# Will this change to a Trainium2 kernel pass its check?

The kernel runs 3 model parts in a row (tinyllama, hgrn, minicpm2) on the 8 cores of one Trainium2 chip. It is written with Tile and Bass and kept as a source tree under src/, which a build step joins into one file. The check builds it, runs it in the instruction-level simulator with the race detector on, and compares the outputs with a reference. The source before the change passes.

## The change

~~~diff
--- a/src/hgrn/plan.py
+++ b/src/hgrn/plan.py
@@ -15,7 +15,7 @@
     ("xg2_allT", 768, "upA", "tail"), ("xg2_allD", 3328, "qkv3", "proj3"),
     ("row4", 512, "gatesB", "proj3", 4), ("hid2", 1024, "gatesB", "up3", 4),
     ("part2", 4096, "tail", "up3", 3), ("part2T", 768, "tail", "up3"),
-    ("recv2A", 4096, "upA", "up3"), ("recv2T", 768, "upA", "qkv3"), ("recv2B", 4096, "qkv3", "up3"), ("recv2D", 3328, "qkv3", "up3"),
+    ("recv2A", 4096, "qkv3", "up3"), ("recv2T", 768, "upA", "qkv3"), ("recv2B", 4096, "qkv3", "up3"), ("recv2D", 3328, "qkv3", "up3"),
     ("y1", 1536, "proj2", "fin3"), ("x3", 100, "proj2", "up3"), ("x3_all", 832, "upA", "qkv3"),
 ]
 def rows_192(name):
--- a/src/minicpm2/plan.py
+++ b/src/minicpm2/plan.py
@@ -27,11 +27,11 @@
     w = ins["minicpm2_w_down"].rearrange("(k p) n -> p k n", p=120)
     return [(t[:, k, at : at + 512], w[:, k, at : at + 512]) for k in range(4) for at in range(0, 1536, 512)]
 LOADS = [
-    Load("k_past", "tail", "qkv3", _past("minicpm2_k_past")),
-    Load("wq3", "tail", "qkv3", by_ktiles(KT, 320, 4, lambda ins: [(at, ins["minicpm2_w_" + x]) for at, x in ((0, "q"), (192, "k"), (256, "v"))])),
+    Load("k_past", "gatesB", "tail", _past("minicpm2_k_past")),
+    Load("wq3", "gatesB", "qkv3", by_ktiles(KT, 320, 4, lambda ins: [(at, ins["minicpm2_w_" + x]) for at, x in ((0, "q"), (192, "k"), (256, "v"))])),
     Load("v_past", "tail", "mix", _past("minicpm2_v_past")),
     Load("wp3", "tail", "proj3", rows_192("minicpm2_w_o_own")),
-    Load("wgu3", "scores", "up3", by_ktiles(KT, 960, 1, lambda ins: [(0, ins["minicpm2_w_gate"]), (480, ins["minicpm2_w_up"])])),
+    Load("wgu3", "qkv3", "up3", by_ktiles(KT, 960, 1, lambda ins: [(0, ins["minicpm2_w_gate"]), (480, ins["minicpm2_w_up"])])),
     Load("wd3", "mix", "up3", [([120, 4, 1536], _down)]),
 ]
 EXCHANGES = {
--- a/src/schedule.py
+++ b/src/schedule.py
@@ -15,9 +15,9 @@
     ("mixA", "mixB", "xg1A", "xg1 sums A", "mixC", "xg1B", "xg1 sums B", "xg1C", "xg1 sums C"),
     (
         "part1A", "y0A", "y0 sums A", "part1B", "part1C", "y0B", "y0 sums B", "zA", "y0C", "y0 sums C", "zB", "xg2A",
-        "xg2 sums A", "zT", "xg2T", "xg2 sums T", "xg2B", "xg2 sums B", "zD", "part2A", "part2T", "x3",
+        "xg2 sums A", "zT", "xg2T", "xg2 sums T", "xg2B", "xg2 sums B", "zD", "part2T", "x3",
     ),
-    ("xg2D", "xg2 sums D", "part2B", "m", "x4", "part2D", "y2"),
+    ("xg2D", "xg2 sums D", "part2B", "m", "x4", "part2D", "part2A", "y2"),
 )
 UP, DOWN = (6, 0, 1, 2), (3, 4, 5)
 ORDERED = {getattr(mybir.EngineType, e) for e in ("PE", "Activation", "DVE", "Pool", "SP")}
@@ -35,8 +35,7 @@
         with tc.manual_schedule(engines=ORDERED):
             start(cx)
             tinyllama(cx)
-            hgrn(cx)
-            minicpm2(cx)
+            minicpm2(cx, hgrn(cx))
             cx.exchange.finish()
 def start(cx):
     consts.warm(cx)
@@ -84,15 +83,19 @@
     go(mlp1.down(cx, A, DOWN))
     some(scale, 1)
     up, summed = mlp1.up(cx, C, UP, scale), finish1.reduce(cx, A, 3)
-    for unit in range(3):
+    for piece in range(3):
         last = some(up, 1)
-        p2.finish_gates(cx, 2 * unit)
-        p2.finish_gates(cx, 2 * unit + 1)
+        p2.finish_gates(cx, piece)
     cx.stream.hold(last)
+    some(summed, 1)
+    p2.finish_gates(cx, 3)
     go(summed)
 def hgrn(cx):
     cx.stream.feed("wgu2_rest", "wd2")
-    go(mlp1.down(cx, B, DOWN), mlp1.down(cx, C, DOWN))
+    go(mlp1.down(cx, B, DOWN))
+    for piece in (4, 5):
+        p2.finish_gates(cx, piece)
+    go(mlp1.down(cx, C, DOWN))
     gated, summed = gates.run(cx, A, (6, 0, 1, 2, 4)), finish1.reduce(cx, B, 5)
     some(gated, 2)
     some(summed, 1)
@@ -100,7 +103,10 @@
     stored = finish1.store(cx, A, (3, 5))
     some(stored, 2)
     go(finish1.reduce(cx, C, 3))
-    go(gates.run(cx, B, (6, 0, 1, 2, 4)), scan.run(cx, B, [B]))
+    gated = gates.run(cx, B, (6, 0, 1, 2, 4))
+    cx.stream.hold(some(gated, 1))
+    cx.stream.feed("wq3", "k_past")
+    go(gated, scan.run(cx, B, [B]))
     a, sent, up = project2.run(cx, A, A, 3), scan.run(cx, C, [TAIL, BODY]), mlp2.up(cx, A, (3, 4), mlp2.row(cx, A))
     some(a, 2)
     gated = gates.run(cx, C, (5, 6, 0, 1, 2))
@@ -109,36 +115,44 @@
     some(sent, 1)
     qkv3.prepare(cx)
     go(stored, finish1.store(cx, B, (3, 5)))
-    stored = finish1.store(cx, C, (5, 6))
+    some(up, 2)
+    projected, turning = project2.run(cx, TAIL, C, 6), cache.turn(cx, (0, 1, 2, 5))
+    cx.stream.hold(some(projected, 1))
+    cx.stream.feed("v_past", "wp3")
+    go(projected, up, project2.run(cx, B, B, 5), sent)
+    few, scale = mlp2.few(cx, TAIL, (0, 1)), mlp2.row(cx, B)
+    some(few, 1)
+    some(turning, 2)
+    go(few)
+    some(scale, 1)
+    up, stored = mlp2.up(cx, B, (3, 4), scale), finish1.store(cx, C, (0, 1))
+    some(turning, 2)
     some(stored, 2)
     some(up, 2)
-    go(project2.run(cx, TAIL, C, 6), stored)
-    go(up, project2.run(cx, B, B, 5), sent, mlp2.down(cx, A, (2, 3, 4)))
-    few, scale, turning = mlp2.few(cx, TAIL, (0, 1)), mlp2.row(cx, B), cache.turn(cx, (0, 1, 2, 3))
-    cx.stream.hold(some(few, 1))
-    cx.stream.feed("wq3", "k_past", "v_past", "wp3")
-    go(few)
-    some(scale, 1)
-    go(mlp2.up(cx, B, (4, 5), scale), finish2.reduce(cx, TAIL, TAIL, 6), turning)
-def minicpm2(cx):
+    go(finish2.reduce(cx, TAIL, TAIL, 6), turning, stored)
+    return up
+def minicpm2(cx, b):
     asking, scored, mixed = qkv3.run(cx), scores.run(cx), mix.run(cx)
     cx.stream.hold(some(asking, 1))
+    cx.stream.feed("wgu3")
     go(project2.run(cx, BODY, C, 6), asking)
-    cx.stream.feed("wgu3")
     some(scored, 1)
-    go(mlp2.down(cx, B, (4, 5, 6)), scored)
+    go(b, scored)
     cx.stream.feed("wd3")
-    go(mixed)
+    go(mlp2.down(cx, B, (4, 5, 7)), mixed)
     scale = mlp2.row(cx, BODY)
     some(scale, 1)
     go(mlp2.up(cx, BODY, (2, 3), scale))
-    go(project3.run(cx), mlp2.down(cx, BODY, (4, 5, 6)))
-    go(finish2.reduce(cx, A, A, 1), finish2.reduce(cx, B, B, 2))
+    go(project3.run(cx), mlp2.down(cx, BODY, (4, 5, 6)), mlp2.down(cx, A, (4, 5, 6)))
     raised = mlp3.up(cx)
     some(raised, 12)
-    finish2.turn(cx, A, 1)
+    go(finish2.reduce(cx, B, B, 2))
     finish2.turn(cx, B, 3)
-    go(raised, mlp3.down(cx), finish2.reduce(cx, BODY, BODY, 2))
+    go(raised, mlp3.down(cx), finish2.reduce(cx, BODY, BODY, 2), finish2.reduce(cx, A, A, 1))
     finish2.turn(cx, C, 3)
-    go(finish3.run(cx))
+    finish2.turn(cx, A, 4)
+    last = finish3.run(cx)
+    some(last, 1)
+    matmul.keep_warm(cx, 10240, 5)
+    go(last)
 
~~~

## Review

The diff moves loads, reorders exchanges in src/schedule.py and calls finish_gates with pieces 1 to 5 in new places. This look, which follows from those names, asks where finish_gates and keep_warm are defined and used, where hold, feed and turn are defined, and where recv2A and part2A appear across src.

~~~text
$ grep -rnE 'finish_gates|keep_warm|def (hold|feed|turn|reduce|store|few|row|some|go|up|down)\b|recv2|part2A|k_past|wq3' src
src/minicpm2/config.py:11:    "minicpm2_k_past": (None, EIGHT, None, None),
src/minicpm2/mlp.py:5:def up(cx):
src/minicpm2/mlp.py:21:def down(cx):
src/minicpm2/plan.py:30:    Load("k_past", "tail", "qkv3", _past("minicpm2_k_past")),
src/minicpm2/plan.py:31:    Load("wq3", "tail", "qkv3", by_ktiles(KT, 320, 4, lambda ins: [(at, ins["minicpm2_w_" + x]) for at, x in ((0, "q"), (192, "k"), (256, "v"))])),
src/minicpm2/cache.py:5:def turn(cx, ring):
src/minicpm2/cache.py:11:            blocks = [(k * 128, past(cx, "k_past", 2 * j + two, k)) for k in range(BLOCKS)]
src/minicpm2/qkv.py:29:        last = nc.tensor.matmul(ps[:], lhsT=h[:, k // 2, k % 2, :], rhs=cx.stream.ktile("wq3", k), start=k == 0, stop=k == KT - 1)
src/schedule.py:18:        "xg2 sums A", "zT", "xg2T", "xg2 sums T", "xg2B", "xg2 sums B", "zD", "part2A", "part2T", "x3",
src/schedule.py:55:    matmul.keep_warm(cx, 7168, 4)
src/schedule.py:89:        p2.finish_gates(cx, 2 * unit)
src/schedule.py:90:        p2.finish_gates(cx, 2 * unit + 1)
src/schedule.py:119:    cx.stream.feed("wq3", "k_past", "v_past", "wp3")
src/common/stream.py:21:    def feed(self, *names, count=None):
src/common/stream.py:26:    def hold(self, instruction):
src/common/weave.py:5:def some(stage, units):
src/common/vectors.py:27:def turn(cx):
src/common/matmul.py:9:def keep_warm(cx, columns, bank):
src/common/exchange.py:45:    def hold(self, instruction):
src/tinyllama/inputs.py:28:def turn(cx, t):
src/tinyllama/mlp.py:9:def row(cx, chunk):
src/tinyllama/mlp.py:36:def up(cx, chunk, ring, scale=()):
src/tinyllama/mlp.py:49:def down(cx, chunk, ring):
src/tinyllama/finish.py:4:def reduce(cx, chunk, bank):
src/tinyllama/finish.py:14:def store(cx, chunk, ring):
src/hgrn/mlp.py:4:def row(cx, whole, on_pool=True):
src/hgrn/mlp.py:6:def up(cx, part, ring, scale=()):
src/hgrn/mlp.py:22:def down(cx, part, ring):
src/hgrn/mlp.py:35:    recv = cx["recv2" + part.name]
src/hgrn/mlp.py:37:def few(cx, part, banks):
src/hgrn/plan.py:18:    ("recv2A", 4096, "upA", "up3"), ("recv2T", 768, "upA", "qkv3"), ("recv2B", 4096, "qkv3", "up3"), ("recv2D", 3328, "qkv3", "up3"),
src/hgrn/plan.py:37:def finish_gates(cx, piece):
src/hgrn/plan.py:47:        "part2": [("recv2", c.name, [128, 8, 2 * c.n], BF16)],
src/hgrn/finish.py:4:def reduce(cx, part, whole, bank):
src/hgrn/finish.py:7:    residual.reduce_received(cx, cx["recv2" + part.name], old, y[:, :, part.lo : part.lo + part.n], (bank,))
src/hgrn/finish.py:18:def turn(cx, chunk, bank):
~~~

The grep answered where these names are defined: finish_gates in src/hgrn/plan.py:37, cache.turn in src/minicpm2/cache.py:5, keep_warm in src/common/matmul.py:9, feed and hold in src/common/stream.py. This look asks what schedule is in force: the existing order of src/schedule.py on lines 70 to 145, with hgrn, minicpm2 and what comes just before them, since the diff reorders them.

~~~text
$ cat -n src/schedule.py | sed -n '70,145p'
70	    some(scale, 1)
71	    some(up, 3)
72	    go(scale)
73	    scale = mlp1.row(cx, B)
74	    some(up, 2)
75	    some(scale, 1)
76	    some(up, 2)
77	    go(scale, up)
78	    up, scale = mlp1.up(cx, B, UP), mlp1.row(cx, C)
79	    some(up, 1)
80	    some(c, 3)
81	    some(up, 1)
82	    go(c, up)
83	    cx.stream.feed("wgu2")
84	    go(mlp1.down(cx, A, DOWN))
85	    some(scale, 1)
86	    up, summed = mlp1.up(cx, C, UP, scale), finish1.reduce(cx, A, 3)
87	    for unit in range(3):
88	        last = some(up, 1)
89	        p2.finish_gates(cx, 2 * unit)
90	        p2.finish_gates(cx, 2 * unit + 1)
91	    cx.stream.hold(last)
92	    go(summed)
93	def hgrn(cx):
94	    cx.stream.feed("wgu2_rest", "wd2")
95	    go(mlp1.down(cx, B, DOWN), mlp1.down(cx, C, DOWN))
96	    gated, summed = gates.run(cx, A, (6, 0, 1, 2, 4)), finish1.reduce(cx, B, 5)
97	    some(gated, 2)
98	    some(summed, 1)
99	    go(gated, summed, scan.run(cx, A, [A]))
100	    stored = finish1.store(cx, A, (3, 5))
101	    some(stored, 2)
102	    go(finish1.reduce(cx, C, 3))
103	    go(gates.run(cx, B, (6, 0, 1, 2, 4)), scan.run(cx, B, [B]))
104	    a, sent, up = project2.run(cx, A, A, 3), scan.run(cx, C, [TAIL, BODY]), mlp2.up(cx, A, (3, 4), mlp2.row(cx, A))
105	    some(a, 2)
106	    gated = gates.run(cx, C, (5, 6, 0, 1, 2))
107	    some(gated, 2)
108	    go(a, gated)
109	    some(sent, 1)
110	    qkv3.prepare(cx)
111	    go(stored, finish1.store(cx, B, (3, 5)))
112	    stored = finish1.store(cx, C, (5, 6))
113	    some(stored, 2)
114	    some(up, 2)
115	    go(project2.run(cx, TAIL, C, 6), stored)
116	    go(up, project2.run(cx, B, B, 5), sent, mlp2.down(cx, A, (2, 3, 4)))
117	    few, scale, turning = mlp2.few(cx, TAIL, (0, 1)), mlp2.row(cx, B), cache.turn(cx, (0, 1, 2, 3))
118	    cx.stream.hold(some(few, 1))
119	    cx.stream.feed("wq3", "k_past", "v_past", "wp3")
120	    go(few)
121	    some(scale, 1)
122	    go(mlp2.up(cx, B, (4, 5), scale), finish2.reduce(cx, TAIL, TAIL, 6), turning)
123	def minicpm2(cx):
124	    asking, scored, mixed = qkv3.run(cx), scores.run(cx), mix.run(cx)
125	    cx.stream.hold(some(asking, 1))
126	    go(project2.run(cx, BODY, C, 6), asking)
127	    cx.stream.feed("wgu3")
128	    some(scored, 1)
129	    go(mlp2.down(cx, B, (4, 5, 6)), scored)
130	    cx.stream.feed("wd3")
131	    go(mixed)
132	    scale = mlp2.row(cx, BODY)
133	    some(scale, 1)
134	    go(mlp2.up(cx, BODY, (2, 3), scale))
135	    go(project3.run(cx), mlp2.down(cx, BODY, (4, 5, 6)))
136	    go(finish2.reduce(cx, A, A, 1), finish2.reduce(cx, B, B, 2))
137	    raised = mlp3.up(cx)
138	    some(raised, 12)
139	    finish2.turn(cx, A, 1)
140	    finish2.turn(cx, B, 3)
141	    go(raised, mlp3.down(cx), finish2.reduce(cx, BODY, BODY, 2))
142	    finish2.turn(cx, C, 3)
143	    go(finish3.run(cx))
~~~

The lines showed the old feed of wq3 and k_past at src/schedule.py:119 and the old end of hgrn at line 122, but not how phase names like tail or gatesB bound memory. Since the diff rewrites these phase bounds in src/minicpm2/plan.py, this look asks what sizes and phases its tiles carry and what the plan's first lines are.

~~~text
$ cat -n src/minicpm2/plan.py | sed -n '1,60p'
1	from src.common.ctx import BF16
2	from src.common.stream import Load, by_ktiles
3	from src.hgrn.plan import rows_192
4	from src.minicpm2.config import BLOCKS, KT, PAIRS, SEQS
5	BUFFERS = [
6	    ("kT3", PAIRS * 642 * 2, "tail", "scores"),
7	    ("h3", KT * 24 * 2, "qkv3", "qkv3"), ("flat3", 1280, "qkv3", "qkv3"), ("angles3", 128, "proj2", "qkv3"),
8	    ("rot3", 1024, "qkv3", "qkv3", 3), ("turned3", 512, "qkv3", "qkv3"), ("new_v", 128, "proj2", "mix"),
9	    ("qz", 1880, "proj2", "scores"), ("own3", 48, "proj2", "mix"), ("spread3", 48, "mix", "mix"),
10	    ("p3", 1284, "scores", "mix"), ("pT3", 720, "mix", "mix"), ("p_new", 144, "proj2", "mix"),
11	    ("m4", 768, "mix", "mix"), ("mA", 48, "mix", "fin3"), ("mB", 48, "mix", "fin3"),
12	    ("m_full", 384, "qkv3", "proj3"), ("m_half", 448, "qkv3", "proj3"),
13	    ("xn3", 192, "proj3", "proj3"), ("sq3", 96, "proj3", "proj3"), ("x4", 100, "proj2", "fin3"), ("x4_all", 832, "qkv3", "fin3"),
14	    ("h4", KT * 24 * 2, "up3", "up3"), ("side3", 960, "up3", "up3"), ("hid3", 960, "up3", "up3"), ("hidT3", 192, "up3", "up3"),
15	    ("part3", 768, "up3", "fin3"), ("y2", 768, "fin3", "fin3"), ("recv3", 6144, "qkv3", "fin3"), ("landing", 12288, "qkv3", "fin3"), ("y1_own", 1536, "mix", "fin3"),
16	]
17	STEP = 3
18	def _past(name):
19	    def piece(b):
20	        def fill(ins, t):
21	            return [(t[:], ins[name].rearrange("b h (p k) e -> p (b h) (k e)", k=BLOCKS)[:, b : b + STEP])]
22	        return [128, STEP, BLOCKS * 64], fill
23	    return [piece(b) for b in range(0, SEQS, STEP)]
24	def past(cx, name, b, k):
25	    return cx.stream.arrived[name][b // STEP][:, b % STEP, k * 64 : k * 64 + 64]
26	def _down(ins, t):
27	    w = ins["minicpm2_w_down"].rearrange("(k p) n -> p k n", p=120)
28	    return [(t[:, k, at : at + 512], w[:, k, at : at + 512]) for k in range(4) for at in range(0, 1536, 512)]
29	LOADS = [
30	    Load("k_past", "tail", "qkv3", _past("minicpm2_k_past")),
31	    Load("wq3", "tail", "qkv3", by_ktiles(KT, 320, 4, lambda ins: [(at, ins["minicpm2_w_" + x]) for at, x in ((0, "q"), (192, "k"), (256, "v"))])),
32	    Load("v_past", "tail", "mix", _past("minicpm2_v_past")),
33	    Load("wp3", "tail", "proj3", rows_192("minicpm2_w_o_own")),
34	    Load("wgu3", "scores", "up3", by_ktiles(KT, 960, 1, lambda ins: [(0, ins["minicpm2_w_gate"]), (480, ins["minicpm2_w_up"])])),
35	    Load("wd3", "mix", "up3", [([120, 4, 1536], _down)]),
36	]
37	EXCHANGES = {
38	    "m": [("m_full", "", [128, 8, SEQS], BF16), ("m_half", "", [128, 9, SEQS], BF16)],
39	    "x4": [("x4_all", "", [128, 8, 50], BF16)],
40	    "y2": [("recv3", "", [128, 8, 384], BF16), ("landing", "", [128, 8, 768], BF16)],
41	}
~~~

The lines gave k_past the life tail to qkv3 and kT3 tail to scores, but did not show how the names place memory. The diff moves part2A to the third exchange group and recv2A to start at qkv3, so peers write there. This look asks what the hold in src/common/exchange.py, line 45, guards and when a peer may write.

~~~text
$ cat -n src/common/exchange.py | sed -n '1,80p'
1	from concourse import mybir
2	from concourse.replica_groups import get_cc_xor_peer_info
3	from src.common.ctx import F32
4	GROUPS = [list(range(8))]
5	ARMS = 256
6	FROM_ALL = "recv3"
7	SLOTS = 64
8	LOOSE = 6
9	ROWS = "R p f -> S p R f"
10	class Exchange:
11	    def __init__(self, cx, groups):
12	        self.cx, self.groups, self.at, self.todo, self.unread = cx, groups, -1, [], {}
13	        self._open_next()
14	    def _open_next(self):
15	        self.at += 1
16	        if self.at == len(self.groups):
17	            return
18	        cx, group = self.cx, self.groups[self.at]
19	        self.todo = [name for name, _ in group]
20	        self._settle()
21	        landing = [self._landing(*tile) for _, tiles in group for tile in tiles]
22	        slots = SLOTS if self.at == 0 else 2 * len(group)
23	        self.opening = cx.tc.collective(replica_groups=GROUPS, shared_outs=landing, sems=slots, stream=f"group{self.at % 2}")
24	        self.cc = self.opening.__enter__()
25	        self.free = list(self.cc.sems)
26	    def _landing(self, buffer, chunk, shape, dtype):
27	        tile = self.cx.tile(buffer, shape, dtype, chunk)
28	        if buffer == FROM_ALL:
29	            self.cx.nc.gpsimd.memset(tile[:], 0.0)
30	        return tile[:]
31	    def _sent(self, name):
32	        assert self.todo.pop(0) == name, name
33	        if not self.todo:
34	            self.opening.__exit__(None, None, None)
35	            self._open_next()
36	    def _settle(self, loose=LOOSE):
37	        self.free_sources(*list(self.unread)[: max(len(self.unread) - loose, 0)])
38	    def free_sources(self, *names):
39	        for name in names:
40	            if name in self.unread:
41	                cc, slot, count, sources = self.unread.pop(name)
42	                cc.wait_inc(slot, count, acquire_for_writing=sources, block_collective=True)
43	    def finish(self):
44	        self._settle(0)
45	    def hold(self, instruction):
46	        cx = self.cx
47	        gate = cx.nc.gpsimd.memset(cx.tile("tiny", [1, 1], F32)[:], 0.0)
48	        how = mybir.DependencyInfo(mybir.DependencyClass.Sync, mybir.DependencyReason.DATA)
49	        cx.tc.add_manual_dep(gate.ins, instruction.ins.name, how, reason="one exchange after the other")
50	    def send(self, name, parts, form="repeat"):
51	        assert self.todo[0] == name, (self.todo, name)
52	        self._settle()
53	        cc, arrived, read = self.cc, self.free.pop(), self.free.pop()
54	        total = 0
55	        for dst, src, pattern in parts:
56	            total += cc.remote_dma_broadcast_einops(dst, src, remote_sem=arrived, local_sem=read, **{form: pattern})
57	        cc.wait_inc(arrived, total, acquire=[dst for dst, _, _ in parts])
58	        count = len(parts) * self.cx.nc.gpsimd.remote_dma_broadcast_local_sem_inc
59	        self.unread[name] = (cc, read, count, [src for _, src, _ in parts])
60	        self._sent(name)
61	    def send_192(self, name, full, half, sent_full, sent_half):
62	        self.send(name, [(full, sent_full, ROWS), (half[0:64, 1:9], sent_half, ROWS), (half[64:128, 0:8], sent_half, ROWS)])
63	    def send_words(self, name, dst, src):
64	        self.send(name, [(dst[:].bitcast(F32), src[:].bitcast(F32), ROWS)])
65	    def send_to_rank0(self, name, parts):
66	        assert self.todo[0] == name, (self.todo, name)
67	        cx, cc, arrived = self.cx, self.cc, [self.free.pop() for _ in parts]
68	        for arm in cx.tc.SwitchCoreId([mybir.EngineType.Pool], n=ARMS):
69	            rank = arm.logical % 8
70	            peer = _route(arm, rank, 0)
71	            for (dst, slot, src), slots in zip(parts, arrived):
72	                for to, what in zip(slot(rank), src):
73	                    cc.remote_dma(to, what, remote_sem=slots, pid=peer.peer_pid, routing_id=peer.peer_routing_id, dma_engine_mask=peer.peer_dma_mask)
74	            if rank == 0:
75	                for (dst, slot, src), slots in zip(parts, arrived):
76	                    engines = len(src) * sum(bin(_route(arm, r, 0).peer_dma_mask).count("1") for r in range(8))
77	                    cc.wait_inc(slots, engines, acquire=[dst])
78	        self._sent(name)
79	def _route(arm, sender, receiver):
80	    return get_cc_xor_peer_info(arm.logical - arm.logical % 8 + sender, sender ^ receiver, node_id_4=arm.node_id_4)
~~~

The feed and hold names of the diff are defined in src/common/stream.py at lines 21 and 26 by the first grep. This look asks how a Load's first and last phase place its memory, what order the stream issues its pieces in, and what hold makes them wait for.

~~~text
$ cat -n src/common/stream.py | sed -n '1,80p'
1	from concourse import mybir
2	from src.common.ctx import BF16
3	RING = 6
4	class Load:
5	    def __init__(self, name, first, last, pieces, aside=False):
6	        self.name, self.first, self.last, self.pieces, self.aside = name, first, last, pieces, aside
7	    def buffers(self):
8	        out = []
9	        for i, (shape, *_) in enumerate(self.pieces):
10	            size = 2
11	            for n in shape[1:]:
12	                size *= n
13	            out.append((f"{self.name}.{i}", size, self.first, self.last))
14	        return out
15	class Stream:
16	    def __init__(self, cx, loads):
17	        self.cx, self.turn, self.gate, self.depth = cx, 0, None, RING
18	        self.loads = {load.name: load for load in loads}
19	        self.arrived = {load.name: [] for load in loads}
20	        self.ring = [cx.tc.alloc_semaphore(f"weights{i}") for i in range(RING)]
21	    def feed(self, *names, count=None):
22	        for name in names:
23	            todo = self.loads[name].pieces[len(self.arrived[name]) :]
24	            for shape, fill, *prepare in todo[:count]:
25	                self._start(name, shape, fill, *prepare)
26	    def hold(self, instruction):
27	        self.gate = instruction
28	    def _start(self, name, shape, fill, prepare=None):
29	        cx, aside = self.cx, self.loads[name].aside
30	        if aside:
31	            semaphore, queue = cx.tc.alloc_semaphore(f"aside {name}{len(self.arrived[name])}"), cx.nc.scalar
32	        else:
33	            semaphore, queue = self.ring[self.turn % self.depth], cx.nc.sync
34	            self.turn += 1
35	        tile = cx.tile(f"{name}.{len(self.arrived[name])}", shape, BF16)
36	        parts = fill(cx.ins, tile)
37	        if prepare is not None:
38	            prepare(cx.nc, tile)
39	        with cx.tc.tile_critical(name="load", done={(semaphore, 16 * len(parts)): [tile]}):
40	            section = cx.tc.active_crit_inst
41	            for dst, src in parts:
42	                queue.dma_start(out=dst, in_=src).then_inc(semaphore, 16)
43	        if self.gate is not None and not aside:
44	            how = mybir.DependencyInfo(mybir.DependencyClass.Sync, mybir.DependencyReason.DATA)
45	            cx.tc.add_manual_dep(section, self.gate.ins.name, how, reason="weights held for an exchange")
46	            self.gate = None
47	        self.arrived[name].append(tile)
48	    def ktile(self, name, k, *more):
49	        for tile in [tile for load in (name, *more) for tile in self.arrived[load]]:
50	            if k < tile.shape[1]:
51	                return tile[:, k, :]
52	            k -= tile.shape[1]
53	        raise IndexError((name, k))
54	def by_columns(w, width=512):
55	    return [(at, w[:, at : at + width]) for at in range(0, w.shape[1], width)]
56	def by_ktiles(count, columns, chunk, parts):
57	    def piece(k, n):
58	        def fill(ins, t):
59	            out = []
60	            for at, src in parts(ins):
61	                src = src.rearrange("(kt p) n -> p kt n", p=128)[:, k : k + n]
62	                out.append((t[:, :, at : at + src.shape[2]], src))
63	            return out
64	        return [128, n, columns], fill
65	    return [piece(k, min(chunk, count - k)) for k in range(0, count, chunk)]
~~~

The exchange lines showed that the next group's landing tiles are allocated when a group's last send is made (lines 31 to 35), and stream lines 28 to 47 that a feed allocates its tile at once. Neither showed placement. The diff moves finish1.store of C after the first turning units, so this look asks which tiles src/tinyllama/finish.py reads in store.

~~~text
$ cat -n src/tinyllama/finish.py | sed -n '1,30p'
1	from concourse import mybir
2	from src.common import residual, transpose
3	from src.common.ctx import ACT, BF16
4	def reduce(cx, chunk, bank):
5	    nc, n = cx.nc, chunk.n
6	    y = cx.tile("y0", [128, 2, n], BF16, chunk.name)
7	    residual.reduce_received(cx, cx["recv1" + chunk.name], cx["xn1" + chunk.name][:], y[:], (bank,))
8	    residual.gather(cx, chunk, y, "y0")
9	    sq = cx.tile("sq", [128, 2, n], BF16, "y0" + chunk.name)
10	    nc.scalar.activation(out=sq[:], in_=y[:], func=ACT.Square)
11	    yield
12	    residual.send_sums(cx, chunk, "y0")
13	    yield
14	def store(cx, chunk, ring):
15	    nc, every = cx.nc, cx["y0_all" + chunk.name]
16	    rows = cx.tile("y0_rows", [128, 2, 8, 128], BF16)
17	    for half, copy in enumerate((nc.vector.tensor_copy, nc.scalar.copy)):
18	        ps = cx.bank([128, 8, 128], BF16, ring)
19	        for i in range(8):
20	            transpose.to_bank(cx, ps[:, i, :], [(0, every[:, 4 * half + i // 2, (i % 2) * 128 : (i % 2) * 128 + 128])])
21	        copy(rows[:, half], ps[:])
22	        yield
23	    for arm in cx.tc.SwitchCoreId([mybir.EngineType.SP], n=128):
24	        if arm.logical % 8 == 0:
25	            nc.sync.dma_start(out=cx.outs[0][chunk.lo : chunk.lo + 128], in_=rows[:].rearrange("p h i c -> p (h i c)"))
26	    yield
~~~

The lines answered that store reads y0_allC into y0_rows (lines 15 to 21), then starts an SP output DMA in its third unit (line 25). This look, which follows from y0_rows and kT3, asks where those buffers and the phases are laid out: plan entries that name these phases and the code that turns phase names into offsets.

~~~text
$ grep -rnE '"(start|gatesB|upA|tail|qkv3|proj2|scores|mix|up3|fin3|proj3|gates|up1|down1|fin1|proj1|y0_rows|y0_all)"|offset|PHASES|Load\(|def (bank|tile)\b' src
src/minicpm2/plan.py:6:    ("kT3", PAIRS * 642 * 2, "tail", "scores"),
src/minicpm2/plan.py:7:    ("h3", KT * 24 * 2, "qkv3", "qkv3"), ("flat3", 1280, "qkv3", "qkv3"), ("angles3", 128, "proj2", "qkv3"),
src/minicpm2/plan.py:8:    ("rot3", 1024, "qkv3", "qkv3", 3), ("turned3", 512, "qkv3", "qkv3"), ("new_v", 128, "proj2", "mix"),
src/minicpm2/plan.py:9:    ("qz", 1880, "proj2", "scores"), ("own3", 48, "proj2", "mix"), ("spread3", 48, "mix", "mix"),
src/minicpm2/plan.py:10:    ("p3", 1284, "scores", "mix"), ("pT3", 720, "mix", "mix"), ("p_new", 144, "proj2", "mix"),
src/minicpm2/plan.py:11:    ("m4", 768, "mix", "mix"), ("mA", 48, "mix", "fin3"), ("mB", 48, "mix", "fin3"),
src/minicpm2/plan.py:12:    ("m_full", 384, "qkv3", "proj3"), ("m_half", 448, "qkv3", "proj3"),
src/minicpm2/plan.py:13:    ("xn3", 192, "proj3", "proj3"), ("sq3", 96, "proj3", "proj3"), ("x4", 100, "proj2", "fin3"), ("x4_all", 832, "qkv3", "fin3"),
src/minicpm2/plan.py:14:    ("h4", KT * 24 * 2, "up3", "up3"), ("side3", 960, "up3", "up3"), ("hid3", 960, "up3", "up3"), ("hidT3", 192, "up3", "up3"),
src/minicpm2/plan.py:15:    ("part3", 768, "up3", "fin3"), ("y2", 768, "fin3", "fin3"), ("recv3", 6144, "qkv3", "fin3"), ("landing", 12288, "qkv3", "fin3"), ("y1_own", 1536, "mix", "fin3"),
src/minicpm2/plan.py:30:    Load("k_past", "tail", "qkv3", _past("minicpm2_k_past")),
src/minicpm2/plan.py:31:    Load("wq3", "tail", "qkv3", by_ktiles(KT, 320, 4, lambda ins: [(at, ins["minicpm2_w_" + x]) for at, x in ((0, "q"), (192, "k"), (256, "v"))])),
src/minicpm2/plan.py:32:    Load("v_past", "tail", "mix", _past("minicpm2_v_past")),
src/minicpm2/plan.py:33:    Load("wp3", "tail", "proj3", rows_192("minicpm2_w_o_own")),
src/minicpm2/plan.py:34:    Load("wgu3", "scores", "up3", by_ktiles(KT, 960, 1, lambda ins: [(0, ins["minicpm2_w_gate"]), (480, ins["minicpm2_w_up"])])),
src/minicpm2/plan.py:35:    Load("wd3", "mix", "up3", [([120, 4, 1536], _down)]),
src/common/transpose.py:3:    for offset, src in blocks:
src/common/transpose.py:6:        cx.nc.tensor.transpose(ps[at : at + m, offset : offset + k], src, cx["ident"][p : p + k, p : p + k])
src/common/ctx.py:11:    def tile(self, name, shape, dtype, chunk=""):
src/common/ctx.py:13:        offset, step, slots = self.places[place]
src/common/ctx.py:20:        t = self.sbuf.tile(list(shape), dtype, offset=offset + (turn % slots) * step, name=f"{name}{turn}")
src/common/ctx.py:25:    def bank(self, shape, dtype, ring):
src/common/ctx.py:28:        return self.psum.tile(list(shape), dtype, offset=ring[turn % len(ring)] * BANK, name=f"bank{ring[turn % len(ring)]}")
src/common/consts.py:16:    ("sums", 512, "proj", "proj3", 4),
src/common/consts.py:17:    ("sums_all", 512, FIRST, "proj3", 10),
src/common/consts.py:18:    ("pre", 2048, "upA", "proj3", 2),
src/common/consts.py:19:    ("side", 512, "upA", "proj3", 2),
src/common/consts.py:20:    ("lift", 256, "upA", "proj3", 2),
src/common/consts.py:21:    ("sq", 512, "proj", "qkv3", 3),
src/common/vectors.py:23:    Load("vec_rows", "in", "proj", [([OWN, 128], _rows, _clear)], aside=True),
src/common/vectors.py:24:    Load("own_rows", "in", "proj", [([COUNT - OWN, 128], _own_rows)]),
src/common/vectors.py:25:    Load("bias_o", "in", "mix", [([1, 256], lambda ins, t: [(t[:], ins["hgrn_b_o_own"].unsqueeze(0))])]),
src/common/timeline.py:4:    "upA", "upB", "downA", "upC",
src/common/timeline.py:7:    "gatesB",
src/common/timeline.py:8:    "proj2",
src/common/timeline.py:9:    "tail",
src/common/timeline.py:10:    "qkv3", "scores", "mix", "proj3",
src/common/timeline.py:11:    "up3", "fin3",
src/tinyllama/mlp.py:58:    pipeline.sums(cx, "down1", [128, 2, n], ring, 8, [(k, hid[:, k, :]) for k in range(6)], weights, used, (part, lambda s: part[:, s]))
src/tinyllama/plan.py:12:    ("xg1_allA", 4096, "in", "upA"), ("xg1_allB", 4096, "in", "upB"), ("xg1_allC", 4096, "in", "upC"),
(83 lines in all)
~~~

The grep showed kT3 starts at tail, the order proj2, tail, qkv3 in src/common/timeline.py (lines 8 to 10), and explicit offsets at src/common/ctx.py:20; the rest of the 83 lines, y0_rows included, was cut. This look, which follows from the tiles in store, asks in which phases y0_allC and y0_rows end in src/tinyllama/plan.py.

~~~text
$ cat -n src/tinyllama/plan.py | sed -n '1,40p'
1	from src.common.chunks import ALL
2	from src.common.ctx import BF16, F32
3	from src.common.stream import Load, by_columns, by_ktiles
4	from src.tinyllama.config import HIDDEN, KT, TT
5	BUFFERS = [
6	    ("junk", 4096, "in", "attn"), ("h1", 12288, "in", "attn"),
7	    ("gain32", 64, "in", "attn"), ("wide", 1536, "in", "attn"), ("table", 1536, "in", "attn"), ("wkv", 4096, "in", "attn"),
8	    ("raw", 768, "in", "attn", 2), ("both", 1536, "in", "attn", 2), ("turned", 2304, "in", "attn"), ("v", 1152, "in", "attn"),
9	    ("p", 1536, "in", "attn", 4), ("pT", 1536, "in", "attn", 4),
10	    ("mixT", 512, "in", "downB", 3), ("mix_allA", 4096, "in", "proj"), ("mix_allB", 4096, "in", "proj"), ("mix_allC", 4096, "in", "upB"),
11	    ("xn1", 1024, "proj", "gatesA", 3), ("xg1", 512, "proj", "gatesA", 3),
12	    ("xg1_allA", 4096, "in", "upA"), ("xg1_allB", 4096, "in", "upB"), ("xg1_allC", 4096, "in", "upC"),
13	    ("row2", 512, "upA", "upC", 3), ("hid1A", 1536, "upA", "downA"), ("hid1B", 1536, "upB", "downB"), ("hid1C", 1536, "upC", "downB"),
14	    ("part1", 4096, "downA", "gatesB", 2), ("recv1A", 4096, "upA", "upC"), ("recv1B", 4096, "upA", "gatesA"), ("recv1C", 4096, "upA", "gatesA"),
15	    ("y0", 512, "upC", "qkv3", 3), ("y0_rows", 4096, "gatesA", "tail", 2),
16	    ("y0_allA", 4096, "upA", "gatesA"), ("y0_allB", 4096, "upA", "proj2"), ("y0_allC", 4096, "upA", "proj2"),
17	]
18	def _p_major(name, chunk):
19	    def piece(k):
20	        def fill(ins, t):
21	            return [(t[:], ins[name].rearrange("(p kt) n -> p kt n", kt=KT)[:, k : k + chunk])]
22	        return fill
23	    return piece
24	def _kv_piece(ins, t):
25	    return [(t[:, i], ins["tinyllama_w_" + x].rearrange("(p kt) n -> p kt n", kt=KT)) for i, x in enumerate("kv")]
26	def _down_last(ins, t):
27	    return [(t[0:64, 0, at : at + 512], part) for at, part in by_columns(ins["tinyllama_w_down"][640:704])]
28	def _pad(nc, t):
29	    nc.vector.memset(t[64:128, 0], 0.0)
30	_down = by_ktiles(5, 2048, 1, lambda ins: by_columns(ins["tinyllama_w_down"][0:640]))
31	def _x_piece(tile):
32	    def fill(ins, t):
33	        return [(t[:], ins["tinyllama_x"][tile * 128 : tile * 128 + 128])]
34	    return fill
35	def _gain(ins, t):
36	    return [(t[:], ins["tinyllama_g_a"].rearrange("(p kt) -> p kt", kt=KT))]
37	def _angles(ins, t):
38	    return [(t[:, i], ins["tinyllama_" + x].rearrange("(t p) e -> p t e", p=128)) for i, x in enumerate(("cos", "sin"))]
39	def _own(ins, t):
40	    return [(t[:], ins["tinyllama_x_own"].rearrange("(t p) d -> p t d", p=128))]
~~~

The lines showed y0_allC ends at proj2 and y0_rows at tail (lines 15 and 16), while kT3 starts at tail and the diff stores C after turning starts. Hazard one: y0_allC read after its bytes pass to kT3, v_past or wp3. Hazard two: landing tiles over k_past. Where does src/minicpm2/cache.py allocate kT3 and read k_past?

~~~text
$ cat -n src/minicpm2/cache.py | sed -n '1,40p'
1	from src.common import transpose
2	from src.common.ctx import BF16
3	from src.minicpm2.config import BLOCKS, PAIRS
4	from src.minicpm2.plan import past
5	def turn(cx, ring):
6	    nc = cx.nc
7	    kT = cx.tile("kT3", [128, PAIRS, 642], BF16)
8	    for j in range(PAIRS):
9	        ps = cx.bank([128, BLOCKS * 128], BF16, ring)
10	        for two in range(2):
11	            blocks = [(k * 128, past(cx, "k_past", 2 * j + two, k)) for k in range(BLOCKS)]
12	            transpose.to_bank(cx, ps, blocks, at=two * 64)
13	        (nc.scalar.copy if j % 2 else nc.vector.tensor_copy)(kT[:, j, 0:640], ps[:])
14	        yield
~~~

The lines showed that kT3 is one tile allocated in the first unit of turn (line 7), and each unit reads k_past (line 11). This look, which follows from self.places at src/common/ctx.py:13, asks how that table of offsets is built from first and last phases: which code sorts the buffers, tests overlap in time and picks an offset.

~~~text
$ grep -rnE 'places|TIMELINE|BUFFERS|sorted\(|order\.index|\.index\(|LIMIT|BYTES|SBUF|heap|lowest|overlap|def .*place|y0_all' src
src/minicpm2/plan.py:5:BUFFERS = [
src/minicpm2/qkv.py:47:def _place(cx, turned):
src/schedule.py:12:BUFFERS = consts.BUFFERS + p1.BUFFERS + p2.BUFFERS + p3.BUFFERS + [b for load in LOADS for b in load.buffers()]
src/schedule.py:25:    places = arena.solve(BUFFERS)
src/schedule.py:27:        cx = Ctx(tc, dict(ins), outs, sbuf, psum, places)
src/common/ctx.py:6:    def __init__(self, tc, ins, outs, sbuf, psum, places):
src/common/ctx.py:8:        self.sbuf, self.psum, self.places = sbuf, psum, places
src/common/ctx.py:12:        place = name + chunk if name + chunk in self.places else name
src/common/ctx.py:13:        offset, step, slots = self.places[place]
src/common/arena.py:3:LIMIT = 207 * 1024
src/common/arena.py:16:        places, top = _place(sorted(rows, key=lambda r: (-weight[r[1]], r[1])))
src/common/arena.py:17:        if top <= LIMIT:
src/common/arena.py:18:            return places
src/common/arena.py:21:def _place(rows):
src/common/arena.py:22:    placed, places = [], {}
src/common/arena.py:25:        for low, high in sorted((o, o + t) for o, t, f, l in placed if f <= last and first <= l):
src/common/arena.py:30:        places[name] = (at, step, slots)
src/common/arena.py:31:    return places, max(o + t for o, t, _, _ in placed)
src/common/consts.py:4:BUFFERS = [
src/tinyllama/plan.py:5:BUFFERS = [
src/tinyllama/plan.py:16:    ("y0_allA", 4096, "upA", "gatesA"), ("y0_allB", 4096, "upA", "proj2"), ("y0_allC", 4096, "upA", "proj2"),
src/tinyllama/plan.py:62:        "y0": [("y0_all", c.name, every, BF16)],
src/tinyllama/finish.py:15:    nc, every = cx.nc, cx["y0_all" + chunk.name]
src/build.py:112:            self.edit(n.lineno, line.index(n.name.encode(), line.index(b"class " if isinstance(n, ast.ClassDef) else b"def ", n.col_offset) + 4), n.name, self.prefix + n.name)
src/build.py:147:        for line, col, old, new in sorted(set(self.edits), reverse=True):
src/build.py:181:    def place(name):
src/build.py:184:        for x in (*m.imports, *sorted(m.strong)):
src/hgrn/gates.py:9:    x, n = cx["y0_all" + chunk.name], chunk.n
src/hgrn/plan.py:6:BUFFERS = [
~~~

The grep pointed to src/common/arena.py: line 25 tests phase overlap inclusively, so y0_allC (upA to proj2) and kT3 (from tail) may share bytes. The first four turning units allocate and write kT3 before store of C. This look asks how the arena orders buffers and picks offsets, so whether sharing is likely.

~~~text
$ cat -n src/common/arena.py | sed -n '1,32p'
1	import random
2	from src.common.timeline import STAGE
3	LIMIT = 207 * 1024
4	ALIGN = 32
5	TRIES = 4000
6	def solve(buffers):
7	    rows = []
8	    for name, size, first, last, *slots in buffers:
9	        step, slots = -(-size // ALIGN) * ALIGN, slots[0] if slots else 1
10	        rows.append((step * slots, name, STAGE[first], STAGE[last], step, slots))
11	    assert len({r[1] for r in rows}) == len(rows), "two buffers share a name"
12	    tops = []
13	    for seed in range(TRIES):
14	        shuffle = random.Random(seed)
15	        weight = {r[1]: r[0] * (r[3] - r[2] + 2) * shuffle.uniform(0.4, 1.0) for r in rows}
16	        places, top = _place(sorted(rows, key=lambda r: (-weight[r[1]], r[1])))
17	        if top <= LIMIT:
18	            return places
19	        tops.append(top)
20	    raise AssertionError(f"no room: {min(tops)}; needed by stage {_needed(rows)}")
21	def _place(rows):
22	    placed, places = [], {}
23	    for total, name, first, last, step, slots in rows:
24	        at = 0
25	        for low, high in sorted((o, o + t) for o, t, f, l in placed if f <= last and first <= l):
26	            if at + total <= low:
27	                break
28	            at = max(at, high)
29	        placed.append((at, total, first, last))
30	        places[name] = (at, step, slots)
31	    return places, max(o + t for o, t, _, _ in placed)
32	def _needed(rows):
~~~

The arena answered in part: line 15 weighs buffers with random factors and lines 24 to 28 take the lowest gap free in time, so sharing of kT3 and y0_allC is possible, not shown. This look, which follows from the explicit offset at src/common/ctx.py:20, asks in docs what Tile does when an old tile is read after an overlapping tile was allocated.

~~~text
$ grep -rnE 'overlap|released|deadlock|stale|last (use|read)|after .* (release|free)' docs
(library or docs, not printed)
~~~

The docs lines did not show what Tile does with a read of a tile whose bytes were given away, and no printed line shows the offsets of kT3 or y0_allC. Sharing stays open and is weighed as likely. The bodies of finish_gates, keep_warm, go and some were not read. What does the check show for the changed kernel?

## Verdict

1. The change moves finish1.store of C behind four units of cache.turn, feeds v_past and wp3 before it, ends k_past at tail and sends part2A in the last group.
2. Store reads y0_allC (src/tinyllama/finish.py:15-20), planned upA to proj2 (src/tinyllama/plan.py:16). Before, src/schedule.py:113 issued both transposing units ahead of the feed at line 119 and of turning at line 122. kT3 starts at tail (src/minicpm2/plan.py:6), so the arena may give it the same bytes (src/common/arena.py:25).
3. Now the first turn unit allocates kT3 (src/minicpm2/cache.py:7), and the first four units write it by vector and scalar copies in turn (line 13), ahead of store of C. If the bytes meet, the kT3 copies likely wait for the release of y0_allC, whose last reads are store's transposes. Those need banks 0 and 1, which the first turn units hold until their copies run. That is a cycle.
4. Nothing read orders the two otherwise, and y0_allC was not extended to tail. The offsets were not computed (seeded weights, line 15), so this is open but weighs most.
5. recv2A and other qkv3 landing tiles may share with k_past if x3 is sent before turning ends (src/common/exchange.py:31-35); open, likely only a Pool wait.
6. Bank 7, keep_warm on bank 5, finish_gates and the order of part2D before part2A under go are open.
The likely outcome is a deadlock.

Forecast: deadlock.

## The check

~~~text
tile_stack_tinyllama_hgrn_minicpm2.py: 42 modules, 1585 lines
E   concourse.bass_interp.DeadlockException: Deadlock detected!
E   Tile kT30_3346 (needed by I-3358, InstTensorCopy from src/minicpm2/cache.py:13) is waiting for a slot of tag 'offset=23552 bytes=15424 bufs=1 align_bytes=32' of pool 'arena' (bufs=1); live tiles on the bytes of that tag's free slots: y0_all0_1499.
E   Tile bank1_3373 (needed by I-3374, InstMatmult from src/common/matmul.py:7) is waiting for a slot of tag 'offset=2048 bytes=2048 bufs=1 align_bytes=32' of pool 'banks' (bufs=1); all of that tag's slots are held by bank1_3359.
E   If the tiles on a line above must be live at the same time, raise bufs= for their tag or give some of them another tag.
E   If tiles on the same bytes must be live at the same time, give one of them other bytes, for example with offset= or a larger ring window.
Core 0 deadlocked waiting for tile slot kT30_3346 (space=SB, bytes=1974272, tag=Some("offset=23552 bytes=15424 bufs=1 align_bytes=32_arena_95")) in I-3358
Core 0 deadlocked waiting for tile slot bank1_3373 (space=PSUM, bytes=262144, tag=Some("offset=2048 bytes=2048 bufs=1 align_bytes=32_banks_98")) in I-3374
Core 0 deadlocked waiting for tile slot kT30_3346 (space=SB, bytes=1974272, tag=Some("offset=23552 bytes=15424 bufs=1 align_bytes=32_arena_95")) in I-3370
(cores stuck: [0]; every core's waits and its program are in check.log)
1 failed
~~~

## Finding the cause

The check showed that kT30_3346 waits for the bytes of y0_all0_1499 while bank1 is held, at the build. The name does not tell which chunk it is. This look, which follows from the names in that message, asks what check.log says of y0_all0_1499 and which instructions hold it.

~~~text
$ grep -rnE 'y0_all0_1499|I-3374|I-3358|kT30_3346|bank1_33' check.log
2:Core 0, ins I-3375, InstMatmult from src/common/matmul.py:7 deadlocked waiting for instruction I-3374, InstMatmult from src/common/matmul.py:7 to start in instruction I-3375
314:Core 0, ins I-3422, InstTensorCopy from src/hgrn/mlp.py:61 deadlocked waiting for instruction I-3358, InstTensorCopy from src/minicpm2/cache.py:13 to start in instruction I-3422
475:Core 0, ins I-3468, InstMatmult from src/common/transpose.py:6 deadlocked waiting for instruction I-3374, InstMatmult from src/common/matmul.py:7 to start in instruction I-3468
477:Core 0, ins I-3469, InstMatmult from src/common/transpose.py:6 deadlocked waiting for instruction I-3374, InstMatmult from src/common/matmul.py:7 to start in instruction I-3469
480:Core 0, ins I-3470, InstMatmult from src/common/transpose.py:6 deadlocked waiting for instruction I-3374, InstMatmult from src/common/matmul.py:7 to start in instruction I-3470
483:Core 0, ins I-3471, InstMatmult from src/common/transpose.py:6 deadlocked waiting for instruction I-3374, InstMatmult from src/common/matmul.py:7 to start in instruction I-3471
487:Core 0, ins I-3472, InstMatmult from src/common/transpose.py:6 deadlocked waiting for instruction I-3374, InstMatmult from src/common/matmul.py:7 to start in instruction I-3472
493:Core 0, ins I-3473, InstMatmult from src/common/transpose.py:6 deadlocked waiting for instruction I-3374, InstMatmult from src/common/matmul.py:7 to start in instruction I-3473
500:Core 0, ins I-3474, InstMatmult from src/common/transpose.py:6 deadlocked waiting for instruction I-3374, InstMatmult from src/common/matmul.py:7 to start in instruction I-3474
503:Core 0, ins I-3475, InstMatmult from src/common/transpose.py:6 deadlocked waiting for instruction I-3374, InstMatmult from src/common/matmul.py:7 to start in instruction I-3475
520:Core 0, ins I-3476, InstTensorCopy from src/tinyllama/finish.py:21 deadlocked waiting for instruction I-3374, InstMatmult from src/common/matmul.py:7 to start in instruction I-3476
1641:Core 0, ins I-3855, InstMatmult from src/minicpm2/scores.py:9 deadlocked waiting for instruction I-3358, InstTensorCopy from src/minicpm2/cache.py:13 to complete in instruction I-3855
1693:Core 0, ins I-3867, InstMatmult from src/minicpm2/scores.py:9 deadlocked waiting for instruction I-3358, InstTensorCopy from src/minicpm2/cache.py:13 to complete in instruction I-3867
1912:Core 0, ins I-6629, InstRemoteWaitInc from src/common/stream.py:39 deadlocked waiting for instruction I-3358, InstTensorCopy from src/minicpm2/cache.py:13 to start in instruction I-6629
2034:Core 0, ins I-4044, InstTensorCopy from src/minicpm2/mix.py:15 deadlocked waiting for instruction I-3358, InstTensorCopy from src/minicpm2/cache.py:13 to start in instruction I-4044
4479:Core 0, ins I-4193, InstTensorCopy from src/minicpm2/mix.py:31 deadlocked waiting for instruction I-3358, InstTensorCopy from src/minicpm2/cache.py:13 to start in instruction I-4193
[cut]
~~~

The log did not name the chunk of y0_all0_1499, but lines 475 to 520 show transposes and a copy at src/tinyllama/finish.py:21 behind I-3374, so store waits behind I-3374. Landing tiles opened at x3 while k_past is still read also stayed open. In which unit does src/hgrn/finish.py, found by the first grep, send x3?

~~~text
$ cat -n src/hgrn/finish.py | sed -n '1,40p'
1	from src.common import norm, residual, transpose
2	from src.common.chunks import TAIL, within
3	from src.common.ctx import ACT, BF16, F32
4	def reduce(cx, part, whole, bank):
5	    y = cx.live.get("y1") or cx.tile("y1", [128, 2, 384], BF16)
6	    old = cx["xn2" + whole.name][:, :, within(part, whole)]
7	    residual.reduce_received(cx, cx["recv2" + part.name], old, y[:, :, part.lo : part.lo + part.n], (bank,))
8	    if part is TAIL:
9	        _send_tail(cx, y[:, :, part.lo : part.lo + part.n])
10	    yield
11	def _send_tail(cx, y):
12	    nc = cx.nc
13	    x3, sq = cx["x3"], cx.tile("sq", [128, 2, 24], BF16)
14	    nc.vector.tensor_copy(x3[:, 0:48].rearrange("p (m t) -> p m t", m=2), y)
15	    nc.scalar.activation(out=sq[:], in_=y, func=ACT.Square)
16	    norm.square_sums(cx, sq[:], x3[0:24, 48:50].bitcast(F32), (7,))
17	    cx.exchange.send_words("x3", cx["x3_all"], x3)
18	def turn(cx, chunk, bank):
19	    nc, ps = cx.nc, cx.bank([128, 256], BF16, (bank,))
20	    own = cx.live.get("y1_own") or cx.tile("y1_own", [128, 3, 256], BF16)
21	    for m in range(2):
22	        transpose.to_bank(cx, ps, [(m * 128, cx["y1"][:, m, chunk.lo : chunk.lo + 128])])
23	    nc.scalar.copy(own[:, chunk.lo // 128, :], ps[:])
~~~

The lines answered that x3 is sent in the first unit of reduce for the TAIL part (src/hgrn/finish.py:8-9 and 17); the message names neither k_past nor a landing tile of the last group (y0_all is a landing tile of exchange y0, src/tinyllama/plan.py:62). The named pair is kT3 and y0_all0_1499, likely y0_allC, and src/tinyllama/plan.py:16 ends y0_allC at proj2. Does a life to tail cure it?

The message names kT30_3346, needed by the copy I-3358 at src/minicpm2/cache.py:13, waiting for its slot at bytes 23552 to 38976 (23552 + 15424), on part of which y0_all0_1499, likely y0_allC, is live. The change to src/schedule.py runs four turning units before finish1.store of C. y0_allC ends at proj2 in src/tinyllama/plan.py:16 and kT3 starts at tail, so the arena let them share. The kT3 copies wait for store's last reads of y0_allC. The first two turning units keep banks 0 and 1 until those copies run. The matmul I-3374 of the following work needs bank 1, held by bank1_3359, and PE cannot pass it. check.log lines 475 to 520 show transposes and the copy of store at src/tinyllama/finish.py:21 behind I-3374, which closes the cycle.

~~~diff
--- a/src/tinyllama/plan.py
+++ b/src/tinyllama/plan.py
@@ -13,7 +13,7 @@
     ("row2", 512, "upA", "upC", 3), ("hid1A", 1536, "upA", "downA"), ("hid1B", 1536, "upB", "downB"), ("hid1C", 1536, "upC", "downB"),
     ("part1", 4096, "downA", "gatesB", 2), ("recv1A", 4096, "upA", "upC"), ("recv1B", 4096, "upA", "gatesA"), ("recv1C", 4096, "upA", "gatesA"),
     ("y0", 512, "upC", "qkv3", 3), ("y0_rows", 4096, "gatesA", "tail", 2),
-    ("y0_allA", 4096, "upA", "gatesA"), ("y0_allB", 4096, "upA", "proj2"), ("y0_allC", 4096, "upA", "proj2"),
+    ("y0_allA", 4096, "upA", "gatesA"), ("y0_allB", 4096, "upA", "proj2"), ("y0_allC", 4096, "upA", "tail"),
 ]
 def _p_major(name, chunk):
     def piece(k):
~~~

With y0_allC kept to tail, the arena must give kT3 other bytes, so its copies no longer wait for store of C and the named cycle is gone. The kernel will likely build and pass, provided the arena still finds room under 207 * 1024 bytes.

~~~text
tile_stack_tinyllama_hgrn_minicpm2.py: 42 modules, 1585 lines
Relative error of output 0 in the simulator: 5.338e-03
Relative error of output 1 in the simulator: 7.073e-03
Relative error of output 2 in the simulator: 7.207e-03
1 passed
~~~

## Why

The diff to src/schedule.py issues four units of cache.turn before finish1.store of C, whose transposes read y0_allC. src/tinyllama/plan.py ended y0_allC at proj2 and kT3 starts at tail, so src/common/arena.py could give both the same bytes. At the build, the kT3 copy at src/minicpm2/cache.py:13 waited for bytes of y0_all0_1499; the matmul I-3374 waited for bank1_3359, likely the second turning unit's; store's transposes in check.log waited for I-3374. The run with y0_allC extended to tail passed. The message names no chunk, and a changed life can move other buffers, so chunk C is likely, not isolated. In these runs the kernel passed with store of C issued before kT3 was allocated, or after it with y0_allC planned to tail, and deadlocked with store after it and y0_allC ending at proj2.

Read before the verdict: src/schedule.py:70-145, src/minicpm2/plan.py:1-60, src/common/exchange.py:1-80, src/common/stream.py:1-80, src/tinyllama/finish.py:1-30, src/tinyllama/plan.py:1-40, src/minicpm2/cache.py:1-40, src/common/arena.py:1-32.
